# Will this change to a Trainium2 kernel pass its check?

The kernel runs 3 model parts in a row (pe, gru, lumina) on the 8 cores of one Trainium2 chip. It is written with Tile and Bass and kept as a source tree under src/, which a build step joins into one file. The check builds it, runs it in the instruction-level simulator with the race detector on, and compares the outputs with a reference. The source before the change passes.

## The change

~~~diff
--- a/src/common/consts.py
+++ b/src/common/consts.py
@@ -2,10 +2,10 @@
 from src.common.arena import BF, F32
 ALU = mybir.AluOpType
 AX = mybir.AxisListType
-MATS = ("ident", "rot", "head_mean", "pick0", "pick1")
+MATS = ("ident", "rot", "head_mean")
 FOLDS = ("mix2", "mix4")
 PLAN = {
-    "cst": ("D", 0, (128, 5, 128), BF),
+    "cst": ("D", 0, (128, 3, 128), BF),
     "ident32": ("D", 1280, (128, 128), F32),
     "gmix": ("D", 1792, (128, 2, 128), F32),
     "mhalf": ("D", 2816, (128, 16), F32),
@@ -37,12 +37,6 @@
         nc.vector.tensor_scalar(self.rot[:, 0::2], i32[:, 1::2], -1.0, None, ALU.mult)
     def sums(self, nc):
         i32, v = self.ident32, nc.vector
-        for pick in (self.pick0, self.pick1):
-            v.memset(pick[:, 0:32], 0.0)
-        with nc.allow_low_precision("sums of one 1 and zeros"):
-            by16 = i32[:, :].rearrange("p (j m) -> p m j", j=8)
-            for pick, at in ((self.pick0, 0), (self.pick1, 16)):
-                v.tensor_reduce(out=pick[:, at : at + 16], in_=by16, axis=AX.X, op=ALU.add)
         for mix, n in ((self.mix2, 2), (self.mix4, 4)):
             w = 128 // n
             v.tensor_reduce(out=mix[:, 0:w], in_=i32[:, :].rearrange("p (j m) -> p m j", j=n), axis=AX.X, op=ALU.add)
--- a/src/common/exchange.py
+++ b/src/common/exchange.py
@@ -13,21 +13,20 @@
         body()
         n = cc.remote_dma_broadcast_einops(recv, send, remote_sem=cc.sems[0], repeat=pattern)
         return cc.wait_inc(cc.sems[0], n, acquire=[recv], block_collective=hold)
-def publish(tc, sends, wholes, stream="outputs", body=nothing):
-    with tc.collective(replica_groups=ALL, shared_outs=wholes, sems=1, stream=stream) as cc:
-        body()
-        n = 0
-        for recv, send, pattern, sizes in sends:
-            n += cc.remote_dma_broadcast_einops(recv, send, remote_sem=cc.sems[0], repeat=pattern, sizes=sizes)
-        cc.wait_inc(cc.sems[0], n, acquire=wholes)
 class Wire:
     def __init__(self, tc, name):
-        self.name = name
+        self.name, self.n = name, 0
         self.came, self.left = (tc.alloc_semaphore(f"{name}_{x}") for x in ("came", "left"))
-    def send(self, tc, recv, send, **pattern):
-        with tc.tile_critical(name=f"send_{self.name}", done={(self.left, 16): [recv, send]}):
-            tc.nc.gpsimd.remote_dma_broadcast_einops(recv, send, remote_sem=self.came, local_sem=self.left, **pattern)
+    def put(self, nc, recv, send, **pattern):
+        nc.gpsimd.remote_dma_broadcast_einops(recv, send, remote_sem=self.came, local_sem=self.left, **pattern)
+        self.n += 16
+    def send(self, tc, *pairs, **pattern):
+        done = {}
+        with tc.tile_critical(name=f"send_{self.name}", done=done):
+            for recv, send in pairs:
+                self.put(tc.nc, recv, send, **pattern)
+            done[(self.left, self.n)] = list({x.tensor.name: x.tensor.ap() for pair in pairs for x in pair}.values())
     def need(self, *engines):
         for engine in engines:
-            engine.wait_ge(self.came, 16)
+            engine.wait_ge(self.came, self.n)
 
--- a/src/lumina/load.py
+++ b/src/lumina/load.py
@@ -1,3 +1,4 @@
+from concourse import bass
 from src.common import rope
 from src.lumina import config as c
 def cond(nc, t, ins, stream):
@@ -21,7 +22,11 @@
     k["lcs"] = [x for j, name in enumerate(("lumina_cos", "lumina_sin")) for x in rope.load(stream, sp, ins[name], t["lcs"], j, ((0, 2),))]
     return k
 def mlp_down(nc, t, ins, stream):
-    return {"lw_down": [stream.load(nc.sync, t["lw_down"][:, :, :], ins["lumina_w_down"].rearrange("(c p) n -> p c n", p=128))]}
+    w = ins["lumina_w_down"].rearrange("(c p) n -> p c n", p=128)
+    return {"lw_down": [stream.load(nc.sync, t["lw_down"][:, 16 * i : 16 * i + 16, :], w[:, 16 * i : 16 * i + 16, :]) for i in range(2)]}
+def own_mod5(nc, t, every, pid):
+    flat = every.rearrange("r o f -> (r o f)")[5 * c.D : 6 * c.D].unsqueeze(0)
+    nc.sync.dma_start(out=t["lm5row"][:, :], in_=flat[:, bass.ds(pid * 192, 192)])
 def gate_up(nc, t, ins, stream, i):
     name, m = ("gate", "up")[i % 2], i // 2
     w = ins["lumina_w_" + name].rearrange("(c p) n -> p c n", p=128)
@@ -33,6 +38,6 @@
         return [stream.load(nc.sync, t["lw_oa"][:, four, :], w[0:128, four, :])]
     return [stream.load(nc.sync, t["lw_ob"][64 * odd : 64 * odd + 64, :, :], w[128:192, odd::2, :]) for odd in range(2)]
 def rows(nc, t, every, stream):
-    flat = every.rearrange("r o f -> (r o f)")[2 * c.D : 6 * c.D]
-    return {"mod_rows": [stream.load(nc.sync, t["lmods"][:, :, :], flat.rearrange("(j g f) -> g j f", j=4, g=4))]}
+    flat = every.rearrange("r o f -> (r o f)")[2 * c.D : 5 * c.D]
+    return {"mod_rows": [stream.load(nc.sync, t["lmods"][:, 0:3, :], flat.rearrange("(j g f) -> g j f", j=3, g=4))]}
 
--- a/src/lumina/mlp.py
+++ b/src/lumina/mlp.py
@@ -1,52 +1,50 @@
 from concourse import mybir
+from src.common.exchange import Wire
 from src.lumina import config as c
 AF = mybir.ActivationFunctionType
 ALU = mybir.AluOpType
-BLOCKS = range(3)
-def hidden(nc, a, t, s, stream, tk, k, first=0):
+PIECES = range(4)
+def wires(tc):
+    return [Wire(tc, f"hid{j}") for j in PIECES]
+def hidden(nc, a, t, s, stream, tk, k):
     if k == 0:
         for ticket in tk["lw_gu"]:
             stream.need(nc.tensor, ticket)
     u, m = k // 4, k % 4
-    s.sg.wait(nc.tensor, k - first - 1)
-    s.hd.wait(nc.tensor, k - first - 1)
+    s.sg.wait(nc.tensor, k - 1)
+    s.hd.wait(nc.tensor, k - 1)
     for i, name in enumerate(("lw_gate", "lw_up")):
         out = a.bank(2 * (k % 2) + i, 128).rearrange("p (s i) -> p s i", s=8)
         for ch in range(c.K):
             last = nc.tensor.matmul(out, lhsT=t[name][:, ch, 128 * m : 128 * m + 128], rhs=t["lh2_all"][:, :, ch, 16 * u : 16 * u + 16], start=ch == 0, stop=ch == c.K - 1)
         s.pg.up(last)
-def part(t, name, k):
-    return t[name][:, k % 4, 128 * (k // 4) : 128 * (k // 4) + 128]
-def silu(nc, a, t, s, k, first=0):
-    s.pg.wait(nc.scalar, 2 * (k - first) + 1)
-    s.sg.up(nc.scalar.activation(part(t, "lsg", k), a.bank(2 * (k % 2), 128), AF.Silu))
-def multiply(nc, a, t, s, k, first=0):
-    s.sg.wait(nc.vector, k - first + 1)
-    s.pg.wait(nc.vector, 2 * (k - first) + 2)
-    s.hd.up(nc.vector.tensor_tensor(out=part(t, "lhid", k), in0=a.bank(2 * (k % 2) + 1, 128), in1=part(t, "lsg", k), op=ALU.mult))
-def down(nc, a, t, s, stream, tk, u, n, ms=range(4)):
+def gate(t, k):
+    return t["lsg"][:, k % 4, 128 * (k // 4) : 128 * (k // 4) + 128]
+def silu(nc, a, t, s, k):
+    s.pg.wait(nc.scalar, 2 * k + 1)
+    s.sg.up(nc.scalar.activation(gate(t, k), a.bank(2 * (k % 2), 128), AF.Silu))
+def multiply(nc, a, t, s, k):
+    s.sg.wait(nc.vector, k + 1)
+    s.pg.wait(nc.vector, 2 * k + 2)
+    out = t["lhid"][:, k // 2, 128 * (k % 2) : 128 * (k % 2) + 128]
+    s.hd.up(nc.vector.tensor_tensor(out=out, in0=a.bank(2 * (k % 2) + 1, 128), in1=gate(t, k), op=ALU.mult))
+def send(nc, t, s, wire, j):
+    s.hd.wait(nc.gpsimd, 2 * j + 2)
+    wire.put(nc, t["lhid_all"][:, j, :, :], t["lhid"][:, j, :], repeat="R p f -> S p R f")
+def down(nc, a, t, s, stream, tk, wire, j):
     for ticket in tk["lw_down"]:
         stream.need(nc.tensor, ticket)
-    for m in ms:
-        if u == 0:
-            s.hd.wait(nc.tensor, m + 1)
-        last = nc.tensor.matmul(a.bank(4 + n), lhsT=part(t, "lhid", 4 * u + m), rhs=t["lw_down"][:, m, 512 * n : 512 * n + 512], start=m == 0, stop=m == 3)
-    if m == 3:
-        s.pd.up(last)
-def store(nc, a, t, s, u, n):
-    eng = nc.vector if n == 1 else nc.scalar
-    s.pd.wait(eng, n + 1)
-    out = t[f"lps{u}"][:, 512 * n : 512 * n + 512]
-    s.sent.up(nc.vector.tensor_copy(out, a.bank(4 + n)) if n == 1 else nc.scalar.copy(out, a.bank(4 + n)))
-def reduce(nc, a, t, k, s, u):
-    pick = (k.pick0, k.pick1)[u]
-    for g in range(4):
-        last = nc.tensor.matmul(a.bank(2 * u, c.W, rows=slice(32 * g, 32 * g + 32)), lhsT=pick[:, 0:32], rhs=t[f"lpr{u}"][:, c.W * g : c.W * g + c.W], start=True, stop=True, skip_group_check=True)
-    s.pr.up(last)
-def finish(nc, a, t, s, u):
+    wire.need(nc.tensor)
+    for r in range(8):
+        for h in range(2):
+            last = nc.tensor.matmul(a.bank(4 + j // 2, 192), lhsT=t["lhid_all"][:, j, r, 128 * h : 128 * h + 128], rhs=t["lw_down"][:, 4 * r + 2 * (j % 2) + h, :],
+                                    start=j % 2 + r + h == 0, stop=j % 2 + r + h == 9)
+    s.pd.up(last)
+def finish(nc, a, t, s, u, x):
     v = nc.vector
-    s.pr.wait(v, 1)
-    s.yt.up(v.tensor_tensor(out=t["lt32"][:, :], in0=a.bank(2 * u, c.W), in1=t["mod5"][:, :], op=ALU.mult))
-    s.yt.wait(v, 1)
-    s.y.up(v.tensor_tensor(out=t[f"ly{u}"][:, :], in0=t["lxm"][:, :], in1=t["lt32"][:, :], op=ALU.add))
+    s.pd.wait(v, s.pd.count())
+    if u == 0:
+        x.need(v)
+    s.yt.wait(v, s.yt.up(v.tensor_tensor(out=t["lyt"][:, :], in0=a.bank(4 + u, 192), in1=t["lm5"][:, :], op=ALU.mult)))
+    s.y.up(v.tensor_tensor(out=t[f"ly{u}"][:, :], in0=t["lx_all"][:, u, :], in1=t["lyt"][:, :], op=ALU.add))
 
--- a/src/lumina/mod.py
+++ b/src/lumina/mod.py
@@ -48,9 +48,13 @@
 def spread_rows(nc, a, t, s, stream, tk, i):
     for ticket in tk["mod_rows"]:
         stream.need(nc.tensor, ticket)
-    s.mr.wait(nc.tensor, i - 2)
-    s.mp.up(nc.tensor.matmul(a.bank(5 + i % 3, c.W), lhsT=t["lgroup"][:, :], rhs=t["lmods"][:, i, :], start=True, stop=True))
+    s.mp.up(nc.tensor.matmul(a.bank(5 + i, c.W), lhsT=t["lgroup"][:, :], rhs=t["lmods"][:, i, :], start=True, stop=True))
 def store_rows(nc, a, t, s, i):
     s.mp.wait(nc.scalar, i + 1)
-    s.mr.up(nc.scalar.copy(t[f"mod{2 + i}"][:, :], a.bank(5 + i % 3, c.W)))
+    s.mr.up(nc.scalar.copy(t[f"mod{2 + i}"][:, :], a.bank(5 + i, c.W)))
+def spread_own(nc, a, t, s):
+    s.m1.wait(nc.tensor, 1)
+    s.mp.up(nc.tensor.matmul(a.bank(2, 192), lhsT=t["lone"][:, :], rhs=t["lm5row"][:, :], start=True, stop=True))
+    s.mp.wait(nc.scalar, s.mp.count())
+    s.mr.up(nc.scalar.copy(t["lm5"][:, :], a.bank(2, 192)))
 
--- a/src/lumina/out.py
+++ b/src/lumina/out.py
@@ -1,9 +1,9 @@
-from src.common import exchange
+from src.common.first import to_first
 from src.lumina import config as c
-HALF = c.D // 2
+HALF, COLS = c.D // 2, c.D // 8
 def send(tc, t, u, body):
-    sends = [(t[f"lout{u}"][:, c.W * g : c.W * g + c.W], t[f"ly{u}"][32 * g + 16 * u : 32 * g + 16 * u + 16, :], "R i f -> S (R i) f", None) for g in range(4)]
-    exchange.publish(tc, sends, [t[f"lout{u}"][:, :]], body=body)
+    out = t[f"lout{u}"]
+    to_first(tc, [(lambda rank: out[:, COLS * rank : COLS * rank + COLS], t[f"ly{u}"][:, :])], [out[:, :]], f"y2_{u}", body)
 def store(nc, t, out, u, here):
     rows = out.rearrange("(n p) d -> p n d", n=2)
     nc.sync.dma_start(out=rows[:, u, 0:HALF], in_=t[f"lout{u}"][:, 0:HALF], cond=here[0])
--- a/src/lumina/plan.py
+++ b/src/lumina/plan.py
@@ -30,13 +30,15 @@
     "lw_ob": ("A", 24576, (128, 4, 1536), BF),
     "lw_gate": ("B", 0, (128, 12, 512), BF),
     "lw_up": ("B", 12288, (128, 12, 512), BF),
-    "lw_down": ("A", 36864, (128, 4, 1536), BF),
+    "lw_down": ("A", 36864, (128, 32, 192), BF),
+    "lxs": ("A", 49152, (32, 8, 192), F32),
+    "lout1": ("A", 55296, (128, 1536), BF),
     "lmods": ("C", 0, (4, 4, 384), F32),
     "lgroup": ("C", 6144, (4, 128), F32),
+    "lone": ("C", 6656, (1, 128), F32),
     "mod2": ("D", 4096, (128, 384), F32),
     "mod3": ("D", 5632, (128, 384), F32),
     "mod4": ("D", 7168, (128, 384), F32),
-    "mod5": ("D", 8704, (128, 384), F32),
     "lt32": ("D", 10240, (128, 384), F32),
     "lxm": ("D", 11776, (128, 384), F32),
     "lh1": ("D", 15872, (128, 192), BF),
@@ -65,13 +67,13 @@
     "lh2_all": ("B", 30720, (128, 8, 12, 32), BF),
     "lsg": ("B", 36864, (128, 4, 256), F32),
     "lhid": ("B", 40960, (128, 4, 256), BF),
-    "lps0": ("B", 43008, (128, 1536), BF),
-    "lps1": ("B", 46080, (128, 1536), BF),
-    "lpr0": ("B", 49152, (128, 1536), BF),
-    "lpr1": ("B", 52224, (128, 1536), BF),
-    "lout0": ("B", 55296, (128, 1536), BF),
-    "lout1": ("B", 58368, (128, 1536), BF),
-    "ly0": ("B", 64512, (128, 384), BF),
-    "ly1": ("B", 62464, (128, 384), BF),
+    "lhid_all": ("B", 44032, (128, 4, 8, 256), BF),
+    "lout0": ("B", 60416, (128, 1536), BF),
+    "ly0": ("B", 63488, (128, 192), BF),
+    "ly1": ("B", 63872, (128, 192), BF),
+    "lyt": ("B", 64256, (128, 192), F32),
+    "lx_all": ("B", 24576, (128, 2, 192), F32),
+    "lm5": ("B", 26112, (128, 192), F32),
+    "lm5row": ("B", 26880, (1, 192), F32),
 }
 
--- a/src/lumina/proj.py
+++ b/src/lumina/proj.py
@@ -24,4 +24,9 @@
     s.xt.wait(v, 1)
     s.xm.up(v.tensor_tensor(out=t["lxm"][:, :], in0=t["gyl"][:, :], in1=t["lt32"][:, :], op=ALU.add))
     s.xm.wait(v, 1)
+def unfold(nc, t, s):
+    s.xm.wait(nc.scalar, 1)
+    s.rp.wait(nc.scalar, 1)
+    for g in range(4):
+        s.xs.up(nc.scalar.copy(t["lxs"][:, 2 * g : 2 * g + 2, :].rearrange("p s f -> p (s f)"), t["lxm"][32 * g : 32 * g + 32, :]))
 
--- a/src/lumina/sections.py
+++ b/src/lumina/sections.py
@@ -11,7 +11,7 @@
         done[(s.fin.sem, s.fin.n)] = []
 def attend(tc, a, t, k, ins, stream, tk, every, rows):
     nc = tc.nc
-    s = Sems(tc, "la", own="sd yp fin", pe="pj pv ms st2 po pe mp", act="q0 lr rs ex ln rc mr", dve="h2 on vs sq qg tt ro gr rs2")
+    s = Sems(tc, "la", own="sd yp fin", pe="pj pv ms st2 po pe mp", act="q0 lr rs ex ln rc mr", dve="h2 on vs sq qg tt ro gr m1 rs2")
     done = {}
     a.used.clear()
     with tc.tile_critical(name="lumina_attention", done=done):
@@ -31,9 +31,8 @@
             attention.weigh(nc, a, t, s, h)
         gru_out.early(nc, a, t, s)
         s.gr.wait(nc.tensor, 1)
-        for i in range(4):
+        for i in range(3):
             mod.spread_rows(nc, a, t, s, stream, tk, i)
-        warm(nc, a, t, 8, 2)
         nc.scalar.preload_act_table_set("natural_log_exp_and_others")
         for j in range(3):
             qkv.add_bias(nc, a, t, s, j)
@@ -42,11 +41,15 @@
         for i in range(2):
             attention.exponentials(nc, a, t, s, i)
         attention.invert(nc, a, t, s)
-        for i in range(4):
+        for i in range(3):
             mod.store_rows(nc, a, t, s, i)
+        mod.spread_own(nc, a, t, s)
+        s.mr.wait(nc.tensor, 4)
+        warm(nc, a, t, 8, 2)
         s.mr.wait(nc.sync, 4)
         tk["lw_gu"] += [load.gate_up(nc, t, ins, stream, i) for i in (2, 3)]
         s.gr.up(nc.vector.tensor_copy(t["lgroup"][:, :].rearrange("k (g m) -> k g m", g=4), k.ident32[0:4, 0:4].unsqueeze(2).broadcast_to([4, 4, 32])))
+        s.m1.up(nc.vector.memset(t["lone"][:, :], 1.0))
         s.on.up(nc.vector.memset(t["lV"][:, :, :], 1.0))
         nc.vector.memset(t["lsend"][0:64, :, 1, :], 0.0)
         s.on.wait(nc.vector, 1)
@@ -63,7 +66,7 @@
         close(nc, a, s, done, "dve act pe", [(s.sd, ["lsend"]), (s.yp, ["gyp"])], [every])
 def project(tc, a, t, k, ins, stream, tk, heads):
     nc = tc.nc
-    s = Sems(tc, "lo", own="ho fin", pe="pj fm ht", act="rl rp", dve="rb m4 xt xm st fi fo hs hr")
+    s = Sems(tc, "lo", own="ho xs fin", pe="pj fm ht", act="rl rp", dve="rb m4 xt xm st fi fo hs hr")
     done = {}
     a.used.clear()
     with tc.tile_critical(name="lumina_projection", done=done):
@@ -80,52 +83,37 @@
         ln.normalize_second(nc, t, s)
         ln.transpose(nc, a, t, k, s, t["lh2"], 4, 3)
         ln.store(nc, a, t, s, t["lh2_own"][:, :, :], 4, 3)
-        warm(nc, a, t, 20)
-        close(nc, a, s, done, "dve pe act", [(s.ho, ["lh2_own"])])
-def first_tile(tc, a, t, k, stream, tk, rows):
+        proj.unfold(nc, t, s)
+        warm(nc, a, t, 12)
+        close(nc, a, s, done, "dve pe act", [(s.ho, ["lh2_own"]), (s.xs, ["lxs"])])
+def first_tile(tc, a, t, k, stream, tk, rows, pieces, x):
     nc = tc.nc
-    s = Sems(tc, "lm", own="sent hd fin", pe="pg pd", act="sg")
+    s = Sems(tc, "lm", own="hd y fin", pe="pg pd", act="sg", dve="yt")
     done = {}
     a.used.clear()
     with tc.tile_critical(name="lumina_mlp_0", done=done):
-        rows.need(nc.tensor, nc.sync)
-        for i in range(5):
+        rows.need(nc.tensor)
+        for i in range(8):
             mlp.hidden(nc, a, t, s, stream, tk, i)
             mlp.silu(nc, a, t, s, i)
             mlp.multiply(nc, a, t, s, i)
-        for n in mlp.BLOCKS:
-            mlp.down(nc, a, t, s, stream, tk, 0, n)
-            mlp.store(nc, a, t, s, 0, n)
-        close(nc, a, s, done, "dve act pe", [(s.sent, ["lps0"]), (s.hd, [0, 1, "lsg", "lhid"])])
-def second_tile(tc, a, t, k, stream, tk):
+        for j in mlp.PIECES:
+            mlp.send(nc, t, s, pieces[j], j)
+        for j in range(2):
+            mlp.down(nc, a, t, s, stream, tk, pieces[j], j)
+        mlp.finish(nc, a, t, s, 0, x)
+        pieces[3].need(nc.sync)
+        for wire in pieces:
+            done[(wire.left, wire.n)] = []
+        close(nc, a, s, done, "dve act pe", [(s.y, ["ly0"])])
+def second_tile(tc, a, t, k, stream, tk, pieces, x):
     nc = tc.nc
-    s = Sems(tc, "ln", own="hd fin", pe="pg", act="sg")
+    s = Sems(tc, "ln", own="y fin", pe="pd", dve="yt")
     done = {}
     a.used.clear()
     with tc.tile_critical(name="lumina_mlp_1", done=done):
-        for i in range(5, 8):
-            mlp.hidden(nc, a, t, s, stream, tk, i, 5)
-            mlp.silu(nc, a, t, s, i, 5)
-            mlp.multiply(nc, a, t, s, i, 5)
-        close(nc, a, s, done, "dve act pe", [(s.hd, [0, 1, "lsg", "lhid"])])
-def second_down(tc, a, t, k, stream, tk):
-    nc = tc.nc
-    s = Sems(tc, "lq", own="sent fin", pe="pd")
-    done = {}
-    a.used.clear()
-    with tc.tile_critical(name="lumina_mlp_2", done=done):
-        for n in mlp.BLOCKS:
-            mlp.down(nc, a, t, s, stream, tk, 1, n)
-            mlp.store(nc, a, t, s, 1, n)
-        warm(nc, a, t, 8)
-        close(nc, a, s, done, "dve act pe", [(s.sent, ["lps1"])])
-def finish(tc, a, t, k, u):
-    nc = tc.nc
-    s = Sems(tc, f"lf{u}", own="y fin", pe="pr", dve="yt")
-    done = {}
-    a.used.clear()
-    with tc.tile_critical(name=f"lumina_sum_{u}", done=done):
-        mlp.reduce(nc, a, t, k, s, u)
-        mlp.finish(nc, a, t, s, u)
-        close(nc, a, s, done, "dve pe", [(s.y, [f"ly{u}"])])
+        for j in range(2, 4):
+            mlp.down(nc, a, t, s, stream, tk, pieces[j], j)
+        mlp.finish(nc, a, t, s, 1, x)
+        close(nc, a, s, done, "dve pe", [(s.y, ["ly1"])])
 
--- a/src/main.py
+++ b/src/main.py
@@ -1,9 +1,9 @@
 from src.schedule import run
 MESH = ("core_a", "core_b", "hbm")
 def input_shard_spec():
-    cols = {n: (None, MESH) for n in ("pe_w_q", "pe_w_k", "pe_w_v", "lumina_w_mod", "lumina_w_q", "lumina_w_k", "lumina_w_v", "lumina_w_gate", "lumina_w_up")}
+    cols = {n: (None, MESH) for n in ("pe_w_q", "pe_w_k", "pe_w_v", "lumina_w_mod", "lumina_w_q", "lumina_w_k", "lumina_w_v", "lumina_w_gate", "lumina_w_up", "lumina_w_down")}
     vecs = {n: (MESH,) for n in ("pe_b_q", "pe_b_k", "pe_b_v", "lumina_b_mod")}
-    return cols | vecs | {"gru_h0": (MESH, None), "lumina_w_down": (MESH, None)}
+    return cols | vecs | {"gru_h0": (MESH, None)}
 def tile_stack_pe_gru_lumina_kernel(tc, ins, outs):
     run(tc, ins, outs)
 
--- a/src/schedule.py
+++ b/src/schedule.py
@@ -8,7 +8,8 @@
 from src.gru import section as gru_section
 from src.gru.plan import PLAN as GRU_PLAN
 from src.lumina import attention_true_max as l_true_max
-from src.lumina import mod, sections
+from src.lumina import load as l_load
+from src.lumina import mlp, mod, sections
 from src.lumina import out as l_out
 from src.lumina.plan import EARLY as LUMINA_EARLY
 from src.lumina.plan import PLAN as LUMINA_PLAN
@@ -30,7 +31,8 @@
     k.sums(nc)
     tc.no_sync_barrier()
     stream = Stream(tc)
-    rows, heads, rows2 = (exchange.Wire(tc, x) for x in ("rows", "heads", "rows2"))
+    rows, heads, rows2, x = (exchange.Wire(tc, n) for n in ("rows", "heads", "rows2", "x"))
+    pieces = mlp.wires(tc)
     def before_mix():
         tk = front.section(tc, a, t, k, ins, stream)
         tc.no_sync_barrier()
@@ -49,35 +51,33 @@
     tc.no_sync_barrier()
     to_first(tc, pe_out.send_g(t, y0_g), [y0_g[:, :]], "y0_g")
     tc.no_sync_barrier()
-    rows.send(tc, t["hn_all"][:, :, :, :], t["hn_own"][:, :, :], repeat="R p q i -> S p R q i")
+    rows.send(tc, (t["hn_all"][:, :, :, :], t["hn_own"][:, :, :]), repeat="R p q i -> S p R q i")
     tc.no_sync_barrier()
     to_first(tc, pe_out.send_e(t, y0_e), [y0_e[:, :]], "y0_e")
     flag = l_true_max.load_flag(nc, t)
     tc.no_sync_barrier()
     sections.arrive(tc, rows)
+    l_load.own_mod5(nc, t, every, pid)
     pe_out.store(nc, y0_g, outs[0], pid == 0)
     tc.no_sync_barrier()
     sections.attend(tc, a, t, k, ins, stream, tk, every, rows)
     l_true_max.again(tc, a, t, k, flag)
     tc.no_sync_barrier()
-    heads.send(tc, t["lrecv"][:, :, :, :], t["lsend"][:, :, :, :], rearrange="R p S n i -> S p R n i")
+    heads.send(tc, (t["lrecv"][:, :, :, :], t["lsend"][:, :, :, :]), rearrange="R p S n i -> S p R n i")
     tc.no_sync_barrier()
     to_first(tc, gru_out.sends(t, y1), [y1[:, :]], "y1")
     tc.no_sync_barrier()
     sections.project(tc, a, t, k, ins, stream, tk, heads)
     tc.no_sync_barrier()
-    rows2.send(tc, t["lh2_all"][:, :, :, :], t["lh2_own"][:, :, :], repeat="R p q i -> S p R q i")
-    sums = lambda u, body: exchange.scatter(tc, [(t[f"lpr{u}"][:, :], t[f"lps{u}"][:, :])], "R (S i) f -> S (R i) f", body)
-    here = pid == 0, pid_act == 0
-    sums(0, lambda: sections.first_tile(tc, a, t, k, stream, tk, rows2))
+    rows2.send(tc, (t["lh2_all"][:, :, :, :], t["lh2_own"][:, :, :]), repeat="R p q i -> S p R q i")
+    x.send(tc, *((t["lx_all"][:, u, :], t["lxs"][16 * u : 16 * u + 16, :, :]) for u in range(2)), rearrange="R j S f -> S (R j) f")
+    tc.no_sync_barrier()
+    l_out.send(tc, t, 0, lambda: sections.first_tile(tc, a, t, k, stream, tk, rows2, pieces, x))
     tc.no_sync_barrier()
     pe_out.store(nc, y0_e, outs[0], pid == 0)
     nc.sync.dma_start(out=outs[1][:, :], in_=y1[:, :], cond=pid == 0, max_dma_last_dim=4096)
     tc.no_sync_barrier()
-    sections.second_tile(tc, a, t, k, stream, tk)
-    l_out.send(tc, t, 0, lambda: sections.finish(tc, a, t, k, 0))
-    sums(1, lambda: sections.second_down(tc, a, t, k, stream, tk))
-    l_out.send(tc, t, 1, lambda: sections.finish(tc, a, t, k, 1))
+    l_out.send(tc, t, 1, lambda: sections.second_tile(tc, a, t, k, stream, tk, pieces, x))
     for u in range(2):
-        l_out.store(nc, t, outs[2], u, here)
+        l_out.store(nc, t, outs[2], u, (pid == 0, pid_act == 0))
 
~~~

## Review

The diff reorders the end of attend in src/lumina/sections.py: spread_own and a wait on s.mr at 4 now stand before warm, and load.gate_up still waits on s.mr at 4. Which instructions stand before and after these in attend?

~~~text
$ cat -n src/lumina/sections.py | sed -n '1,66p'
1	from src.common.sems import Sems, close
2	from src.common.warm import warm
3	from src.gru import out as gru_out
4	from src.lumina import attention, ln, load, mlp, mod, proj, qkv
5	def arrive(tc, rows):
6	    s = Sems(tc, "lr", own="fin")
7	    done = {}
8	    with tc.tile_critical(name="lumina_rows", done=done):
9	        rows.need(tc.nc.sync)
10	        s.fin.up(tc.nc.sync.drain(fusable=True))
11	        done[(s.fin.sem, s.fin.n)] = []
12	def attend(tc, a, t, k, ins, stream, tk, every, rows):
13	    nc = tc.nc
14	    s = Sems(tc, "la", own="sd yp fin", pe="pj pv ms st2 po pe mp", act="q0 lr rs ex ln rc mr", dve="h2 on vs sq qg tt ro gr rs2")
15	    done = {}
16	    a.used.clear()
17	    with tc.tile_critical(name="lumina_attention", done=done):
18	        tk |= load.rows(nc, t, every, stream)
19	        tk["lw_o"] += load.w_o(nc, t, ins, stream, 2)
20	        tk["lw_gu"].append(load.gate_up(nc, t, ins, stream, 1))
21	        rows.need(nc.tensor)
22	        for j in range(3):
23	            qkv.project(nc, a, t, s, j)
24	        qkv.means_and_turns(nc, a, t, k, s, (0, 1))
25	        qkv.values(nc, a, t, s, 0)
26	        qkv.means_and_turns(nc, a, t, k, s, (2,))
27	        qkv.values(nc, a, t, s, 1)
28	        for h in range(3):
29	            attention.scores(nc, a, t, s, h)
30	        for h in range(3):
31	            attention.weigh(nc, a, t, s, h)
32	        gru_out.early(nc, a, t, s)
33	        s.gr.wait(nc.tensor, 1)
34	        for i in range(4):
35	            mod.spread_rows(nc, a, t, s, stream, tk, i)
36	        warm(nc, a, t, 8, 2)
37	        nc.scalar.preload_act_table_set("natural_log_exp_and_others")
38	        for j in range(3):
39	            qkv.add_bias(nc, a, t, s, j)
40	        qkv.root(nc, a, t, k, s, (0, 1))
41	        qkv.root(nc, a, t, k, s, (2,))
42	        for i in range(2):
43	            attention.exponentials(nc, a, t, s, i)
44	        attention.invert(nc, a, t, s)
45	        for i in range(4):
46	            mod.store_rows(nc, a, t, s, i)
47	        s.mr.wait(nc.sync, 4)
48	        tk["lw_gu"] += [load.gate_up(nc, t, ins, stream, i) for i in (2, 3)]
49	        s.gr.up(nc.vector.tensor_copy(t["lgroup"][:, :].rearrange("k (g m) -> k g m", g=4), k.ident32[0:4, 0:4].unsqueeze(2).broadcast_to([4, 4, 32])))
50	        s.on.up(nc.vector.memset(t["lV"][:, :, :], 1.0))
51	        nc.vector.memset(t["lsend"][0:64, :, 1, :], 0.0)
52	        s.on.wait(nc.vector, 1)
53	        rows.need(nc.vector)
54	        qkv.spread(nc, t, s)
55	        for j in range(3):
56	            qkv.scale_square(nc, t, s, j)
57	        qkv.turn(nc, a, t, s, (0, 1))
58	        qkv.turn(nc, a, t, s, (2,))
59	        for u in range(2):
60	            qkv.store_values(nc, a, t, s, u)
61	        attention.divide(nc, a, t, s)
62	        gru_out.add_early(nc, a, t, s, stream, tk)
63	        close(nc, a, s, done, "dve act pe", [(s.sd, ["lsend"]), (s.yp, ["gyp"])], [every])
64	def project(tc, a, t, k, ins, stream, tk, heads):
65	    nc = tc.nc
66	    s = Sems(tc, "lo", own="ho fin", pe="pj fm ht", act="rl rp", dve="rb m4 xt xm st fi fo hs hr")
~~~

Lines 28-36 of src/lumina/sections.py show attention.scores, attention.weigh and gru_out.early on the way to the rows, so the new write to bank 2 by spread_own follows them in program order; lines 1-66 do not show their banks. Which banks do the calls of src/lumina/attention.py write, and which engine reads each of them?

~~~text
$ cat -n src/lumina/attention.py | sed -n '1,60p'
1	from concourse import mybir
2	from src.common import attend
3	AF = mybir.ActivationFunctionType
4	def heads(t):
5	    r = t["lrope"]
6	    return (r[0:64, 0, :], r[0:64, 1, :]), (r[64:128, 0, :], r[64:128, 1, :]), (r[0:64, 2, :], t["lk2"][:, :])
7	def scores(nc, a, t, s, h):
8	    s.ro.wait(nc.tensor, 1 if h < 2 else 3)
9	    q, keys = heads(t)[h]
10	    for u in range(2):
11	        last = nc.tensor.matmul(a.bank(h, 256, at=256 * u), lhsT=keys[:, 128 * u : 128 * u + 128], rhs=q, start=True, stop=True)
12	    if h:
13	        s.st2.up(last)
14	def exponentials(nc, a, t, s, i):
15	    s.st2.wait(nc.scalar, i + 1)
16	    src, hs = (a.bank(0, 1024), slice(0, 2)) if i == 0 else (a.bank(2), slice(2, 3))
17	    s.ex.up(nc.scalar.activation(t["lP"][:, hs, :, :].rearrange("p h u q -> p (h u q)"), src, AF.Exp, bias=t["lsb"][:, 1:2], scale=t["lsb"][:, 0:1]))
18	def weigh(nc, a, t, s, h):
19	    s.ex.wait(nc.tensor, 1 if h < 2 else 2)
20	    s.vs.wait(nc.tensor, 2)
21	    at = (0, 64, 192)[h]
22	    for u in range(2):
23	        last = nc.tensor.matmul(a.bank(3 + h // 2, 256, at=256 * (h % 2)), lhsT=t["lV"][:, u, at : at + 128], rhs=t["lP"][:, h, u, :], start=u == 0 and h != 1, stop=u == 1, skip_group_check=True)
24	    if h:
25	        s.po.up(last)
26	OUT = ((3, 0, slice(0, 64), slice(64, 128), 0), (3, 256, slice(64, 128), slice(0, 64), 0), (4, 0, slice(64, 128), slice(0, 64), 1))
27	def invert(nc, a, t, s):
28	    for i, hs in enumerate(((0, 1), (2,))):
29	        s.po.wait(nc.scalar, i + 1)
30	        for h in hs:
31	            bank, at, p, sums, slot = OUT[h]
32	            s.ln.up(attend.log_sums(nc, a.bank(bank, 256, rows=sums, at=at), t["lrc"][p, slot, :]))
33	        s.ln.wait(nc.scalar, s.ln.count())
34	        rc = t["lrc"][:, 0, :] if i == 0 else t["lrc"][64:128, 1, :]
35	        s.rc.up(attend.inverse(nc, rc))
36	def divide(nc, a, t, s):
37	    for h, (bank, at, p, _, slot) in enumerate(OUT):
38	        s.rc.wait(nc.vector, 1 if h < 2 else 2)
39	        cut = lambda x: x.rearrange("p (r i) -> p r i", r=8)
40	        s.sd.up(attend.weigh(nc, t["lsend"][p, :, slot, :], cut(a.bank(bank, 256, rows=p, at=at)), cut(t["lrc"][p, slot, :])))
~~~

Bank 2 holds the scores of head 2; the ACT reads it in exponentials, and weigh at line 19 makes the PE wait for s.ex at 2 before head 2, so spread_own follows that read. The diff places lm5row, lx_all, lm5, lhid_all, lout0, lxs, lout1 and lone at new offsets. Which tiles of src/lumina/plan.py share those bytes?

~~~text
$ cat -n src/lumina/plan.py | sed -n '1,78p'
1	from src.common.arena import BF, F32, I32
2	EARLY = {
3	    "w_mod": ("A", 0, (128, 12, 1152), BF),
4	    "modv": ("D", 14336, (65, 384), F32),
5	    "bmod": ("D", 64512, (65, 384), BF),
6	    "lvrow": ("D", 18688, (12, 128), BF),
7	    "condb": ("D", 18944, (128, 12), BF),
8	    "lwraw": ("C", 0, (128, 3, 12, 192), BF),
9	    "lgrow": ("C", 13824, (3, 128), BF),
10	    "lcs": ("C", 14080, (128, 2, 2, 32), BF),
11	    "lcsdup": ("C", 14336, (128, 2, 2, 128), BF),
12	    "modrow": ("D", 42112, (4, 768), F32),
13	    "cosL": ("C", 15872, (128, 256), BF),
14	    "sinL": ("D", 18944, (128, 256), BF),
15	    "scaleT": ("D", 15392, (128, 12), F32),
16	    "modb": ("D", 15680, (128, 12), BF),
17	    "lbias": ("D", 3904, (128, 16), F32),
18	    "lgv": ("D", 3968, (128, 4), F32),
19	    "lraw": ("D", 4000, (128, 12), F32),
20	    "lmv": ("D", 4064, (128, 4), F32),
21	    "lbv": ("D", 64512, (1, 192), BF),
22	    "lgp": ("D", 64256, (1, 128), BF),
23	    "lgs": ("D", 3008, (1, 4), BF),
24	    "lsb": ("D", 2944, (128, 4), F32),
25	    "lflag": ("D", 2976, (1, 1), I32),
26	    "lwqkv": ("D", 31744, (128, 6, 576), BF),
27	}
28	PLAN = {
29	    "lw_oa": ("A", 0, (128, 8, 1536), BF),
30	    "lw_ob": ("A", 24576, (128, 4, 1536), BF),
31	    "lw_gate": ("B", 0, (128, 12, 512), BF),
32	    "lw_up": ("B", 12288, (128, 12, 512), BF),
33	    "lw_down": ("A", 36864, (128, 4, 1536), BF),
34	    "lmods": ("C", 0, (4, 4, 384), F32),
35	    "lgroup": ("C", 6144, (4, 128), F32),
36	    "mod2": ("D", 4096, (128, 384), F32),
37	    "mod3": ("D", 5632, (128, 384), F32),
38	    "mod4": ("D", 7168, (128, 384), F32),
39	    "mod5": ("D", 8704, (128, 384), F32),
40	    "lt32": ("D", 10240, (128, 384), F32),
41	    "lxm": ("D", 11776, (128, 384), F32),
42	    "lh1": ("D", 15872, (128, 192), BF),
43	    "hn_own": ("D", 27520, (128, 6, 32), BF),
44	    "hn_all": ("D", 22528, (128, 8, 6, 32), BF),
45	    "hn2": ("A", 37248, (128, 6, 256), BF),
46	    "lqg": ("A", 40320, (128, 3, 256), BF),
47	    "lsq": ("A", 41856, (128, 3, 256), BF),
48	    "lq0": ("A", 43392, (128, 3, 256), BF),
49	    "lrs": ("A", 44928, (128, 3, 256), BF),
50	    "ltmp": ("A", 46464, (128, 3, 256), BF),
51	    "lrope": ("A", 48000, (128, 3, 256), BF),
52	    "lk2": ("A", 49536, (64, 256), BF),
53	    "lV": ("A", 50048, (128, 2, 320), BF),
54	    "lP": ("A", 51328, (128, 3, 2, 256), BF),
55	    "lln": ("A", 60416, (128, 768), F32),
56	    "lnmx": ("A", 54400, (128, 4), BF),
57	    "lnmT": ("A", 54432, (128, 256), BF),
58	    "lrc": ("A", 54944, (128, 3, 256), F32),
59	    "lsend": ("A", 58016, (128, 8, 2, 32), BF),
60	    "lrecv": ("B", 43008, (128, 8, 2, 32), BF),
61	    "lrb": ("A", 60064, (128, 4, 32), BF),
62	    "lmodh": ("B", 27648, (128, 384), F32),
63	    "lh2": ("B", 29184, (128, 384), BF),
64	    "lh2_own": ("B", 29952, (128, 12, 32), BF),
65	    "lh2_all": ("B", 30720, (128, 8, 12, 32), BF),
66	    "lsg": ("B", 36864, (128, 4, 256), F32),
67	    "lhid": ("B", 40960, (128, 4, 256), BF),
68	    "lps0": ("B", 43008, (128, 1536), BF),
69	    "lps1": ("B", 46080, (128, 1536), BF),
70	    "lpr0": ("B", 49152, (128, 1536), BF),
71	    "lpr1": ("B", 52224, (128, 1536), BF),
72	    "lout0": ("B", 55296, (128, 1536), BF),
73	    "lout1": ("B", 58368, (128, 1536), BF),
74	    "ly0": ("B", 64512, (128, 384), BF),
75	    "ly1": ("B", 62464, (128, 384), BF),
76	}
~~~

The diff lays lxs and lout1 at A 49152 and 55296, lhid_all at B 44032 and lx_all, lm5 and lm5row at B 24576 to 27648. The plan in src/lumina is only one plan; src/schedule.py imports GRU_PLAN too. Which entries of all plans in src/ place tiles in regions A, B and C, and at which offsets?

~~~text
$ grep -rnE '\("[ABC]", *[0-9]+,' src
src/pe/plan.py:3:    "x": ("A", 0, (128, 10, 1024), BF),
src/pe/plan.py:4:    "hT": ("A", 20480, (128, 8, 1280), BF),
src/pe/plan.py:5:    "wraw": ("A", 40960, (128, 3, 8, 128), BF),
src/pe/plan.py:6:    "wqkv": ("A", 47104, (128, 3, 8, 128), BF),
src/pe/plan.py:7:    "hrow0": ("A", 53248, (128, 1024), BF),
src/pe/plan.py:8:    "hrow1": ("A", 55296, (128, 1024), BF),
src/pe/plan.py:10:    "qk0": ("A", 57344, (128, 2, 1280), BF),
src/pe/plan.py:11:    "csrow": ("A", 62464, (128, 2, 10, 32), BF),
src/pe/plan.py:12:    "w_down": ("A", 0, (128, 32, 1024), BF),
src/pe/plan.py:13:    "w_up0": ("B", 0, (128, 8, 2048), BF),
src/pe/plan.py:14:    "w_up1": ("B", 32768, (128, 8, 2048), BF),
src/pe/plan.py:15:    "w_o": ("C", 0, (128, 8, 1024), BF),
src/gru/plan.py:3:    "w_in": ("B", 0, (128, 6, 2304), BF),
src/gru/plan.py:4:    "w_back": ("B", 27648, (128, 6, 2304), BF),
src/gru/plan.py:5:    "gw_o": ("B", 55296, (128, 6, 768), BF),
src/lumina/plan.py:3:    "w_mod": ("A", 0, (128, 12, 1152), BF),
src/lumina/plan.py:8:    "lwraw": ("C", 0, (128, 3, 12, 192), BF),
src/lumina/plan.py:9:    "lgrow": ("C", 13824, (3, 128), BF),
src/lumina/plan.py:10:    "lcs": ("C", 14080, (128, 2, 2, 32), BF),
src/lumina/plan.py:11:    "lcsdup": ("C", 14336, (128, 2, 2, 128), BF),
src/lumina/plan.py:13:    "cosL": ("C", 15872, (128, 256), BF),
src/lumina/plan.py:29:    "lw_oa": ("A", 0, (128, 8, 1536), BF),
src/lumina/plan.py:30:    "lw_ob": ("A", 24576, (128, 4, 1536), BF),
src/lumina/plan.py:31:    "lw_gate": ("B", 0, (128, 12, 512), BF),
src/lumina/plan.py:32:    "lw_up": ("B", 12288, (128, 12, 512), BF),
src/lumina/plan.py:33:    "lw_down": ("A", 36864, (128, 4, 1536), BF),
src/lumina/plan.py:34:    "lmods": ("C", 0, (4, 4, 384), F32),
src/lumina/plan.py:35:    "lgroup": ("C", 6144, (4, 128), F32),
src/lumina/plan.py:45:    "hn2": ("A", 37248, (128, 6, 256), BF),
src/lumina/plan.py:46:    "lqg": ("A", 40320, (128, 3, 256), BF),
src/lumina/plan.py:47:    "lsq": ("A", 41856, (128, 3, 256), BF),
src/lumina/plan.py:48:    "lq0": ("A", 43392, (128, 3, 256), BF),
src/lumina/plan.py:49:    "lrs": ("A", 44928, (128, 3, 256), BF),
src/lumina/plan.py:50:    "ltmp": ("A", 46464, (128, 3, 256), BF),
src/lumina/plan.py:51:    "lrope": ("A", 48000, (128, 3, 256), BF),
src/lumina/plan.py:52:    "lk2": ("A", 49536, (64, 256), BF),
src/lumina/plan.py:53:    "lV": ("A", 50048, (128, 2, 320), BF),
src/lumina/plan.py:54:    "lP": ("A", 51328, (128, 3, 2, 256), BF),
src/lumina/plan.py:55:    "lln": ("A", 60416, (128, 768), F32),
src/lumina/plan.py:56:    "lnmx": ("A", 54400, (128, 4), BF),
(59 lines in all)
~~~

The plan shows w_in of src/gru/plan.py over B 0 to 27648, thus over lx_all, lm5 and lm5row, gw_o over part of lhid_all, and attention tiles of A under lxs and lout1; those lines do not show lifetimes. The diff calls a.bank with counts 192 and c.W. How does src/common/arena.py form banks and placed tiles, and does it order aliasing tiles?

~~~text
$ cat -n src/common/arena.py | sed -n '1,70p'
1	from concourse import mybir
2	BF = mybir.dt.bfloat16
3	F32 = mybir.dt.float32
4	I32 = mybir.dt.int32
5	SIZE = {BF: 2, F32: 4, I32: 4}
6	REGIONS = {"A": (0, 65536), "B": (65536, 65536), "C": (131072, 16384), "D": (147456, 65344)}
7	TOTAL = 212800
8	BANK = 512
9	class Tensors(dict):
10	    def __init__(self, used):
11	        super().__init__()
12	        self.used = used
13	    def __getitem__(self, name):
14	        self.used.add(name)
15	        return super().__getitem__(name)
16	class Arena:
17	    def __init__(self, nc):
18	        self.nc = nc
19	        base = -(-nc.sbuf_base // 32) * 32
20	        self.slab = nc.alloc_sbuf_tensor("arena_slab", [128, TOTAL], mybir.dt.uint8)
21	        self.base = base
22	        self.pairs = [nc.alloc_psum_tensor(f"banks{2 * i}{2 * i + 1}", [128, 2 * BANK], F32) for i in range(4)]
23	        self.used = set()
24	        self.t = Tensors(self.used)
25	    def place(self, plan):
26	        for name, (region, offset, shape, dtype) in plan.items():
27	            start, room = REGIONS[region]
28	            size = SIZE[dtype]
29	            for n in shape[1:]:
30	                size *= n
31	            assert offset % 32 == 0 and offset + size <= room, (name, offset, size, room)
32	            assert name not in self.t, name
33	            self.t[name] = self.nc.alloc_sbuf_tensor_at(name, list(shape), dtype, offset=self.base + start + offset)
34	        return self.t
35	    def bank(self, i, cols=BANK, rows=slice(0, 128), at=0):
36	        start = BANK * (i % 2) + at
37	        assert start + cols <= 2 * BANK
38	        self.used.add(i // 2)
39	        return self.pairs[i // 2][rows, start : start + cols]
40	    def bank_bf(self, i, cols=2 * BANK, rows=slice(0, 128), at=0):
41	        return self.bank(i, cols // 2, rows, at // 2).bitcast(BF)
42	    def whole(self, *names):
43	        out = []
44	        for n in names:
45	            x = self.pairs[n] if isinstance(n, int) else dict.__getitem__(self.t, n)
46	            out.append(x[tuple(slice(None) for _ in x.shape)])
47	        return out
48	    def touched(self, *but):
49	        names = [n for n in self.used if n not in but]
50	        return self.whole(*sorted(names, key=str))
~~~

Arena.place checks bounds but not overlap, and bank notes a pair; old code put warm(nc, a, t, 8, 2) after gru_out.early, while the new one puts the matmul of spread_own into bank 2. Which banks does the code in src/lumina name, so that bank 2 might still hold a result that is read later?

~~~text
$ grep -rnE 'def (early|add_early|warm|again|means_and_turns|root|add_bias|turn|values|store_values|unfold|residual|mlp_down)\(|bank(_bf)?\([^)]|mlp_down\(|\.pairs' src/lumina
src/lumina/proj.py:17:            last = nc.tensor.matmul(a.bank(0, c.W, rows=slice(32 * g, 32 * g + 32)), lhsT=left, rhs=w[:, c.W * g : c.W * g + c.W], start=i == 0, stop=i == 11, skip_group_check=True)
src/lumina/proj.py:23:    s.xt.up(v.tensor_tensor(out=t["lt32"][:, :], in0=a.bank(0, c.W), in1=t["mod2"][:, :], op=ALU.mult))
src/lumina/sections.py:73:        tk |= load.mlp_down(nc, t, ins, stream)
src/lumina/tables.py:13:            last = rope.transpose(nc, t["lcsdup"], j, n, 2, n, k.ident, a.bank(2, 256, at=256 * j))
src/lumina/tables.py:19:        last = nc.vector.tensor_copy(dst, a.bank(2, 256, at=256 * j).rearrange("p (m s i) -> p s m i", m=2, s=8))
src/lumina/mlp.py:14:        out = a.bank(2 * (k % 2) + i, 128).rearrange("p (s i) -> p s i", s=8)
src/lumina/mlp.py:22:    s.sg.up(nc.scalar.activation(part(t, "lsg", k), a.bank(2 * (k % 2), 128), AF.Silu))
src/lumina/mlp.py:26:    s.hd.up(nc.vector.tensor_tensor(out=part(t, "lhid", k), in0=a.bank(2 * (k % 2) + 1, 128), in1=part(t, "lsg", k), op=ALU.mult))
src/lumina/mlp.py:33:        last = nc.tensor.matmul(a.bank(4 + n), lhsT=part(t, "lhid", 4 * u + m), rhs=t["lw_down"][:, m, 512 * n : 512 * n + 512], start=m == 0, stop=m == 3)
src/lumina/mlp.py:40:    s.sent.up(nc.vector.tensor_copy(out, a.bank(4 + n)) if n == 1 else nc.scalar.copy(out, a.bank(4 + n)))
src/lumina/mlp.py:44:        last = nc.tensor.matmul(a.bank(2 * u, c.W, rows=slice(32 * g, 32 * g + 32)), lhsT=pick[:, 0:32], rhs=t[f"lpr{u}"][:, c.W * g : c.W * g + c.W], start=True, stop=True, skip_group_check=True)
src/lumina/mlp.py:49:    s.yt.up(v.tensor_tensor(out=t["lt32"][:, :], in0=a.bank(2 * u, c.W), in1=t["mod5"][:, :], op=ALU.mult))
src/lumina/bound.py:18:    s.lp.up(nc.tensor.matmul(a.bank(0, 1, at=120), lhsT=t["ones"][0:1, :], rhs=t["lgs"][:, 2:3], start=True, stop=True))
src/lumina/bound.py:22:    s.lb.wait(v, s.lb.up(v.tensor_copy(sb[:, 2:3], a.bank(0, 1, at=120))))
src/lumina/attention_true_max.py:8:def again(tc, a, t, k, flag):
src/lumina/attention_true_max.py:15:        ps = a.bank(0, 256)
src/lumina/attention_true_max.py:19:        row = a.bank_bf(1, 128, rows=slice(0, 1))
src/lumina/attention_true_max.py:23:        ps = a.bank(2, 256)
src/lumina/attention_true_max.py:30:        nc.tensor.matmul(a.bank(bank, 256, at=at), lhsT=t["lV"][:, u, v : v + 128], rhs=t["lP"][:, h, u, :], start=u == 0, stop=u == 1)
src/lumina/attention_true_max.py:32:    nc.vector.reciprocal(rc, a.bank(bank, 256, rows=sums, at=at))
src/lumina/attention_true_max.py:34:    attend.weigh(nc, t["lsend"][out, :, slot, :], cut(a.bank(bank, 256, rows=out, at=at)), cut(rc))
src/lumina/mod.py:9:    s.qt.up(nc.tensor.transpose(a.bank_bf(6, 12), t["lvrow"][:, :], k.ident[0:12, 0:12]))
src/lumina/mod.py:12:    s.qs.up(nc.scalar.activation(t["condb"][:, :], a.bank_bf(6, 12), AF.Silu))
src/lumina/mod.py:17:            last = nc.tensor.matmul(a.bank(7, c.W, rows=slice(32 * n, 32 * n + 1)), lhsT=t["condb"][:, ch : ch + 1], rhs=t["w_mod"][:, ch, c.W * n : c.W * n + c.W], start=ch == 0, stop=False)
src/lumina/mod.py:22:        last = nc.tensor.matmul(a.bank(7, c.W, rows=row), lhsT=t["ones"][row, 0:1], rhs=t["bmod"][row, :], start=False, stop=True)
src/lumina/mod.py:28:        s.mv.up(nc.scalar.copy(t["modv"][row, :], a.bank(7, c.W, rows=row)))
src/lumina/mod.py:40:        last = nc.tensor.transpose(a.bank(0, 4, at=4 * q), chunks[:, q, :], k.ident32[0:4, 0:4])
src/lumina/mod.py:44:    ps = a.bank(0, 4 * c.K1).rearrange("p (q n h) -> p n h q", q=c.K1, n=2)
src/lumina/mod.py:52:    s.mp.up(nc.tensor.matmul(a.bank(5 + i % 3, c.W), lhsT=t["lgroup"][:, :], rhs=t["lmods"][:, i, :], start=True, stop=True))
src/lumina/mod.py:55:    s.mr.up(nc.scalar.copy(t[f"mod{2 + i}"][:, :], a.bank(5 + i % 3, c.W)))
src/lumina/fold.py:9:    s.gt.up(nc.tensor.transpose(a.bank_bf(0, 4, at=160)[:, 0:3], t["lgrow"][:, :], k.ident[0:3, 0:3]))
src/lumina/fold.py:18:            last = nc.tensor.matmul(a.bank(4, 1, rows=slice(p, p + m), at=100 + col), lhsT=weight(t, ch, at, m), rhs=t["modb"][:, ch : ch + 1], start=ch == 0, stop=ch == c.K - 1, skip_group_check=True)
src/lumina/fold.py:20:        last = nc.tensor.matmul(a.bank(4, 192, rows=slice(0, 1), at=256), lhsT=t["modb"][:, ch : ch + 1], rhs=weight(t, ch, 384, 192), start=ch == 0, stop=ch == c.K - 1, skip_group_check=True)
src/lumina/fold.py:24:    nc.vector.tensor_copy(t["lgv"][:, 0:3], a.bank_bf(0, 4, at=160)[:, 0:3])
src/lumina/fold.py:26:    nc.vector.tensor_copy(t["lbias"][:, 0:3], a.bank(4, 3, at=100))
src/lumina/fold.py:27:    return nc.vector.tensor_copy(t["lbv"][:, :], a.bank(4, 192, rows=slice(0, 1), at=256))
src/lumina/ln.py:15:    s.fm.up(norm.fold_mix(nc, a.bank(bank, 2), k.mix4, t["lmv"][:, 0:2]))
src/lumina/ln.py:18:    s.fo.up(nc.vector.tensor_copy(t["lmv"][:, 0:2], a.bank(bank, 2)))
src/lumina/ln.py:29:def turn(nc, s, out, h):
src/lumina/ln.py:42:        last = nc.tensor.transpose(a.bank_bf(bank, w, at=w * j), h[0:w, 128 * j : 128 * j + 128], k.ident[0:w, 0:w])
(61 lines in all)
~~~

Outside src/lumina, src/gru/out.py is imported by src/lumina/sections.py and holds early and add_early, which stand on either side of the new matmul in attend. Which bank does early fill, and which engine reads it, after which wait?

~~~text
$ cat -n src/gru/out.py | sed -n '1,60p'
1	from concourse import mybir
2	from src.common.arena import BF
3	from src.gru import config as c
4	ALU = mybir.AluOpType
5	HALVES = ((0, 512, 0), (512, 256, 1))
6	def early(nc, a, t, s):
7	    for at, w, bank in HALVES:
8	        for q in range(c.K):
9	            last = nc.tensor.matmul(a.bank(bank, w, rows=slice(0, 64)), lhsT=t["gst"][:, q, 0:64], rhs=t["gw_o"][:, q, at : at + w], start=q == 0, stop=q == c.K - 1)
10	        s.pe.up(last)
11	def last(nc, a, t, s, stream, tk):
12	    for ticket in tk["gw_o"]:
13	        stream.need(nc.tensor, ticket)
14	    s.r.wait(nc.tensor, c.STEPS)
15	    for q in range(c.K):
16	        s.hm.wait(nc.tensor, 2 * c.STEPS + 1 + q // 3)
17	        for g in range(c.FOLD):
18	            last = nc.tensor.matmul(a.bank(0, c.W, rows=slice(32 * g, 32 * g + 32)), lhsT=t["gst"][:, q, 64:96], rhs=t["gw_o"][:, q, c.W * g : c.W * g + c.W], start=q == 0, stop=q == c.K - 1, skip_group_check=True)
19	    s.pl.up(last)
20	def unfold(nc, a, t, s):
21	    s.yl.wait(nc.tensor, 1)
22	    for half in range(2):
23	        last = nc.tensor.matmul(a.bank(3, c.W, at=c.W * half), lhsT=t["gpick"][:, half, :], rhs=t["gy4"][:, :], start=True, stop=True, skip_group_check=True)
24	    s.pu.up(last)
25	def picks(nc, t, k, s):
26	    for half in range(2):
27	        pick = k.ident.rearrange("p (j b i) -> p j b i", j=2, b=2)[:, :, half, :]
28	        s.se.up(nc.vector.tensor_copy(t["gpick"][:, half, :].rearrange("p (d j i) -> p d j i", d=2, j=2), pick.unsqueeze(1).broadcast_to([128, 2, 2, 32])))
29	def store_unfolded(nc, a, t, s):
30	    s.pu.wait(nc.scalar, 1)
31	    s.yu.up(nc.scalar.copy(t["gyl"][:, :], a.bank(3, 2 * c.W)))
32	def residual(nc, t, s, stream, tk):
33	    v = nc.vector
34	    for ticket in tk["gb4"] + tk["gx4"]:
35	        stream.need(v, ticket)
36	    s.rs.up(v.tensor_tensor(out=t["gx4"][:, :], in0=t["gx4"][:, :], in1=t["gb4"][:, :], op=ALU.add))
37	def add_early(nc, a, t, s, stream, tk):
38	    v = nc.vector
39	    for ticket in tk["gb_o"]:
40	        stream.need(v, ticket)
41	    s.rs2.wait(v, s.rs2.up(v.tensor_tensor(out=t["gyp"][:, :], in0=t["y_g"][0:64, 0:768], in1=t["gb_o"][:, :], op=ALU.add)))
42	    for i, (at, w, bank) in enumerate(HALVES):
43	        s.pe.wait(nc.vector, i + 1)
44	        s.yp.up(nc.vector.tensor_tensor(out=t["gyp"][:, at : at + w], in0=a.bank(bank, w, rows=slice(0, 64)), in1=t["gyp"][:, at : at + w], op=ALU.add))
45	def add_last(nc, a, t, s):
46	    s.pl.wait(nc.vector, 1)
47	    s.rs.wait(nc.vector, 1)
48	    s.yl.up(nc.vector.tensor_tensor(out=t["gy4"][:, :], in0=a.bank(0, c.W), in1=t["gx4"][:, :], op=ALU.add))
49	def buffer(nc):
50	    return nc.dram_tensor("y1_all", [c.STEPS * 128, c.D], BF)
51	def sends(t, buf):
52	    rows = buf[:, :].rearrange("(t r i) f -> r t i f", t=c.STEPS, r=8)
53	    out = [(lambda rank: rows[rank, 0:4], t["gyp"][:, :])]
54	    for g in range(2):
55	        cols = slice(2 * c.W * g, 2 * c.W * g + 2 * c.W)
56	        out.append((lambda rank, cols=cols: rows[rank, 4:6, :, cols], t["gyl"][32 * g : 32 * g + 32, :]))
57	    return out
~~~

Lines 5-10 and 42-44 of src/gru/out.py show early filling banks 0 and 1 and DVE reading them, so early and add_early leave bank 2 alone; the grep for warm was run on src/lumina alone. src/lumina/out.py now calls to_first, imported from src/common/first.py, with a body. How does it order each remote write to lout on core 0?

~~~text
$ cat -n src/common/first.py | sed -n '1,50p'
1	from concourse import mybir
2	from concourse.libnrt import get_dma_mask_from_physical, logical_to_physical_core_id
3	from concourse.replica_groups import CoreAddress
4	from src.common.exchange import ALL, nothing
5	CORES, NODE = 8, 128
6	def route(core):
7	    rank = core % CORES
8	    there = logical_to_physical_core_id(core - rank, 0)
9	    return rank, CoreAddress.from_physical(there), get_dma_mask_from_physical(logical_to_physical_core_id(core, 0), there)
10	def to_first(tc, sends, wholes, stream, body=nothing):
11	    total = len(sends) * sum(bin(route(core)[2]).count("1") for core in range(CORES))
12	    with tc.collective(replica_groups=ALL, shared_outs=wholes, sems=1, stream=stream) as cc:
13	        body()
14	        for arm in tc.SwitchCoreId([mybir.EngineType.Pool], n=NODE):
15	            rank, first, mask = route(arm.logical)
16	            for place, source in sends:
17	                cc.remote_dma(place(rank), source, remote_sem=cc.sems[0], pid=first.pnc, routing_id=first.rid, dma_engine_mask=mask)
18	            if rank == 0:
19	                cc.wait_inc(cc.sems[0], total, acquire=wholes)
~~~

Lines 10-19 of src/common/first.py put body before the Pool switch and let rank 0 wait for the total over its shared lout; the reservation itself sits in tc.collective, which those lines do not show. The diff drops pick0, pick1, mod5 and publish, counts on s.rp in unfold, and adds wires. Where do these names remain, and who allocates semaphores?

~~~text
$ grep -rnE 'pick[01]|mod5|publish\(|s\.rp\b|alloc_semaphore|def (count|up|wait|close|rsqrt)\b|\.xm\b|"gyl"|lxm|def (unload|need|load)\(|clear\(|no_op|touched' src
src/pe/mlp.py:8:def up(nc, a, t, s, stream, tk, m):
src/pe/mlp.py:36:    s.xm.wait(nc.vector, 2)
src/pe/front.py:95:    a.used.clear()
src/pe/ln_m.py:95:        s.xm.up(v.tensor_tensor(out=t["xT"][:, cut, :], in0=a.bank(6 + half, 384).rearrange("p (c r) -> p c r", c=4), in1=shift, op=ALU.add))
src/pe/mlp_section.py:12:    a.used.clear()
src/pe/back.py:10:    a.used.clear()
src/pe/qkv.py:18:def count(turns, engine, ops, m):
src/gru/section.py:16:    a.used.clear()
src/gru/plan.py:27:    "gyl": ("D", 14336, (128, 384), BF),
src/gru/out.py:31:    s.yu.up(nc.scalar.copy(t["gyl"][:, :], a.bank(3, 2 * c.W)))
src/gru/out.py:56:        out.append((lambda rank, cols=cols: rows[rank, 4:6, :, cols], t["gyl"][32 * g : 32 * g + 32, :]))
src/common/arena.py:48:    def touched(self, *but):
src/common/stream.py:7:    def load(self, queue, out, in_):
src/common/stream.py:12:            self.rings[key] = [0, [self.tc.alloc_semaphore(f"load_{name}_{i}") for i in range(depth)]]
src/common/stream.py:20:    def need(self, engine, ticket):
src/common/consts.py:5:MATS = ("ident", "rot", "head_mean", "pick0", "pick1")
src/common/consts.py:40:        for pick in (self.pick0, self.pick1):
src/common/consts.py:44:            for pick, at in ((self.pick0, 0), (self.pick1, 16)):
src/common/rope.py:1:def load(stream, queue, source, csrow, j, blocks):
src/common/exchange.py:16:def publish(tc, sends, wholes, stream="outputs", body=nothing):
src/common/exchange.py:26:        self.came, self.left = (tc.alloc_semaphore(f"{name}_{x}") for x in ("came", "left"))
src/common/exchange.py:30:    def need(self, *engines):
src/common/sems.py:4:        self.sem = tc.alloc_semaphore(name)
src/common/sems.py:10:    def count(self):
src/common/sems.py:12:    def up(self, inst, by=1):
src/common/sems.py:16:    def wait(self, engine, value):
src/common/sems.py:26:        cls.banks.clear()
src/common/sems.py:37:def close(nc, a, s, done, engines, early=(), dram=(), most=None, late=()):
src/common/sems.py:42:        done[(most.sem, most.n)] = a.touched(*named, *late)
src/common/sems.py:45:    done[(s.fin.sem, s.fin.n)] = (a.whole(*late) if most else a.touched(*named)) + list(dram)
src/build.py:158:def load(name):
src/lumina/proj.py:25:    s.xm.up(v.tensor_tensor(out=t["lxm"][:, :], in0=t["gyl"][:, :], in1=t["lt32"][:, :], op=ALU.add))
src/lumina/proj.py:26:    s.xm.wait(v, 1)
src/lumina/sections.py:16:    a.used.clear()
src/lumina/sections.py:68:    a.used.clear()
src/lumina/sections.py:76:        ln.stats(nc, t, s, t["lxm"][:, :])
src/lumina/sections.py:89:    a.used.clear()
src/lumina/sections.py:104:    a.used.clear()
src/lumina/sections.py:115:    a.used.clear()
src/lumina/sections.py:126:    a.used.clear()
(50 lines in all)
~~~

The same names lead to the definition of Sems and close in src/common/sems.py, which src/lumina/sections.py imports at line 1, and the new close calls give xs and y there while dropping the hd entry. What does close make each engine raise, and which tiles does it release at fin?

~~~text
$ cat -n src/common/sems.py | sed -n '1,70p'
1	ENGINES = {"pe": "tensor", "act": "scalar", "dve": "vector", "pool": "gpsimd"}
2	class Sem:
3	    def __init__(self, tc, name):
4	        self.sem = tc.alloc_semaphore(name)
5	        self.n = self.base = 0
6	        self.seen = {}
7	    def rebase(self):
8	        self.base = self.n
9	        return self
10	    def count(self):
11	        return self.n - self.base
12	    def up(self, inst, by=1):
13	        inst.then_inc(self.sem, by)
14	        self.n += by
15	        return self.count()
16	    def wait(self, engine, value):
17	        key = str(engine.engine)
18	        value += self.base
19	        if value > self.base and value > self.seen.get(key, 0):
20	            engine.wait_ge(self.sem, value)
21	            self.seen[key] = value
22	class Sems:
23	    banks = {}
24	    @classmethod
25	    def start(cls):
26	        cls.banks.clear()
27	    def __init__(self, tc, section, own="", **by_engine):
28	        for name in own.split():
29	            setattr(self, name, Sem(tc, f"{section}_{name}"))
30	        for engine, names in by_engine.items():
31	            bank = self.banks.setdefault(engine, [])
32	            for i, name in enumerate(names.split()):
33	                if i == len(bank):
34	                    bank.append(Sem(tc, f"{engine}_{i}"))
35	                assert not hasattr(self, name), name
36	                setattr(self, name, bank[i].rebase())
37	def close(nc, a, s, done, engines, early=(), dram=(), most=None, late=()):
38	    named = [n for _, names in early for n in names]
39	    for sem, names in early:
40	        done[(sem.sem, sem.n)] = a.whole(*names)
41	    if most:
42	        done[(most.sem, most.n)] = a.touched(*named, *late)
43	    for e in engines.split():
44	        s.fin.up(getattr(nc, ENGINES[e]).drain(fusable=True))
45	    done[(s.fin.sem, s.fin.n)] = (a.whole(*late) if most else a.touched(*named)) + list(dram)
~~~

Sems rebases one counter per engine index and close releases touched tiles at fin after drains; no line with s.rp was shown. New code uses pid in bass.ds on the sync queue and waits on s.rp in unfold. Which lines define pid, use dynamic slices, or read w_in, own_mod5's old bytes?

~~~text
$ grep -rnE '\bpid\b|bass\.ds|\brp\b|t\["w_in"\]|every =|lV"\]\[:, :, :\]|rows\.send|def warm|a\.bank\(bank|cc\.sems' src
src/pe/mlp.py:58:            last = nc.tensor.matmul(a.bank(bank, rows=slice(64 * n, 64 * n + 64)), lhsT=t["ones"][0:1, 0:64], rhs=t[x][:, 512 * n : 512 * n + 512], start=bank == 1, stop=True, skip_group_check=True)
src/pe/attention_true_max.py:44:                nc.tensor.matmul(a.bank(bank, Q, at=Q * h), lhsT=t["V"][:, j, 64 * h : 64 * h + 128], rhs=p[:, 512 * h + Q * kt : 512 * h + Q * kt + Q],
src/pe/attention_true_max.py:48:        nc.vector.reciprocal(rc, a.bank(bank, Q, rows=head(1 - h), at=Q * h))
src/pe/attention_true_max.py:50:        attend.weigh(nc, out, cut(a.bank(bank, Q, rows=head(h), at=Q * h)), cut(rc))
src/pe/attention.py:63:        s.cl.up(v.tensor_scalar(cl[head(h)], a.bank(bank, Q, rows=head(1 - h), at=Q * h), FLOOR, None, ALU.max))
src/pe/attention.py:79:        s.nd.up(attend.weigh(nc, out, cut(a.bank(bank, Q, rows=head(h), at=Q * h)), cut(rc[head(h)])))
src/pe/load.py:18:    pid = nc.gpsimd.partition_id()
src/pe/load.py:21:        nc.gpsimd.dma_start(out=t["xo_g"][16 * s : 16 * s + 16, :], in_=g[s, bass.ds(pid * 16, 16), :])
src/pe/load.py:23:        nc.gpsimd.dma_start(out=t["xo_e"][64 * n : 64 * n + 64, :], in_=ins["pe_x"][bass.ds(pid * 64, 64), 512 * n : 512 * n + 512])
src/gru/drive.py:19:        last = pe.matmul(out, lhsT=t["gxT"][:, q, :], rhs=t["w_in"][:, q, at : at + BLOCK], start=q == 0, stop=q == c.K - 1)
src/gru/section.py:14:    s = Sems(tc, "g", own="ho yg fin", pe="pb pr pz pn pl pu dn fm bt yr", act="r z n da rl rp yu", dve="dv h t1 t2 zh on hb hm yl fy y st fi fo hr rs lf lw")
src/gru/load.py:7:    return {"w_in": [stream.load(nc.sync, t["w_in"][:, 3 * m : 3 * m + 3, :], w[:, 3 * m : 3 * m + 3, :]) for m in range(2)]}
src/gru/out.py:9:            last = nc.tensor.matmul(a.bank(bank, w, rows=slice(0, 64)), lhsT=t["gst"][:, q, 0:64], rhs=t["gw_o"][:, q, at : at + w], start=q == 0, stop=q == c.K - 1)
src/gru/out.py:44:        s.yp.up(nc.vector.tensor_tensor(out=t["gyp"][:, at : at + w], in0=a.bank(bank, w, rows=slice(0, 64)), in1=t["gyp"][:, at : at + w], op=ALU.add))
src/schedule.py:38:        pid = nc.sync.partition_id()
src/schedule.py:41:        return tk, (pid, nc.scalar.partition_id())
src/schedule.py:42:    tk, (pid, pid_act) = exchange.scatter(tc, [(t["recv"][:, :, :], t["send"][:, :, :])], body=before_mix)
src/schedule.py:44:    every = mod.gather(tc, t)
src/schedule.py:52:    rows.send(tc, t["hn_all"][:, :, :, :], t["hn_own"][:, :, :], repeat="R p q i -> S p R q i")
src/schedule.py:58:    pe_out.store(nc, y0_g, outs[0], pid == 0)
src/schedule.py:71:    here = pid == 0, pid_act == 0
src/schedule.py:74:    pe_out.store(nc, y0_e, outs[0], pid == 0)
src/schedule.py:75:    nc.sync.dma_start(out=outs[1][:, :], in_=y1[:, :], cond=pid == 0, max_dma_last_dim=4096)
src/common/first.py:17:                cc.remote_dma(place(rank), source, remote_sem=cc.sems[0], pid=first.pnc, routing_id=first.rid, dma_engine_mask=mask)
src/common/first.py:19:                cc.wait_inc(cc.sems[0], total, acquire=wholes)
src/common/warm.py:1:def warm(nc, a, t, n, bank=7, times=4):
src/common/warm.py:4:        nc.tensor.matmul(a.bank(bank, 128 * times).rearrange("p (n c) -> p n c", n=times), lhsT=t["ones"][:, :], rhs=ones, start=True, stop=True)
src/common/exchange.py:7:        for (recv, send), sem in zip(pairs, cc.sems):
src/common/exchange.py:14:        n = cc.remote_dma_broadcast_einops(recv, send, remote_sem=cc.sems[0], repeat=pattern)
src/common/exchange.py:15:        return cc.wait_inc(cc.sems[0], n, acquire=[recv], block_collective=hold)
src/common/exchange.py:21:            n += cc.remote_dma_broadcast_einops(recv, send, remote_sem=cc.sems[0], repeat=pattern, sizes=sizes)
src/common/exchange.py:22:        cc.wait_inc(cc.sems[0], n, acquire=wholes)
src/lumina/sections.py:50:        s.on.up(nc.vector.memset(t["lV"][:, :, :], 1.0))
src/lumina/sections.py:66:    s = Sems(tc, "lo", own="ho fin", pe="pj fm ht", act="rl rp", dve="rb m4 xt xm st fi fo hs hr")
src/lumina/attention_true_max.py:30:        nc.tensor.matmul(a.bank(bank, 256, at=at), lhsT=t["lV"][:, u, v : v + 128], rhs=t["lP"][:, h, u, :], start=u == 0, stop=u == 1)
src/lumina/attention_true_max.py:32:    nc.vector.reciprocal(rc, a.bank(bank, 256, rows=sums, at=at))
src/lumina/attention_true_max.py:34:    attend.weigh(nc, t["lsend"][out, :, slot, :], cut(a.bank(bank, 256, rows=out, at=at)), cut(rc))
src/lumina/mod.py:30:    every = tc.nc.dram_tensor("mod_all", [8, 3, c.W], F32)
src/lumina/ln.py:15:    s.fm.up(norm.fold_mix(nc, a.bank(bank, 2), k.mix4, t["lmv"][:, 0:2]))
src/lumina/ln.py:18:    s.fo.up(nc.vector.tensor_copy(t["lmv"][:, 0:2], a.bank(bank, 2)))
(45 lines in all)
~~~

Schedule line 38 takes pid from nc.sync, so the dynamic slice on the sync queue fits, and src/lumina/mod.py line 30 sizes mod_all at 8 by 3 by c.W; lines raising rp were not shown and stay open. Does lib/concourse order a write by own_mod5 after readers of overlapping placed bytes such as w_in, and how does it define the remote broadcast?

~~~text
$ grep -rnE 'overlap|def remote_dma_broadcast_einops|def ap\(self|def tile_critical|def alloc_sbuf_tensor_at' lib/concourse
(library or docs, not printed)
~~~

Whether Tile orders overlapping placed bytes, and the increments of one broadcast, both remain open, as does the line that raises s.rp. The lifetimes of the aliased tiles and the reservation in tc.collective were not shown either. Does the changed kernel pass?

## Verdict

1. The change splits lumina_w_down by columns, broadcasts hidden pieces, and sends rows and outputs directly. It replaces the partial-sum scatter.
2. Bank 2 in attend: attention.py lines 14-19 make the PE wait for s.ex at 2 after the ACT read the scores. gru/out.py line 7 uses banks 0 and 1. invert and divide read banks 3 and 4; arena.py lines 35-39 put bank 3 at column 512 of the same pair, so no bytes are shared. The new wait for s.mr at 4 holds back warm, which writes bank 2.
3. Rows: three rows take banks 5, 6 and 7, so the dropped wait guarded only reuse of bank 5.
4. Memory: lx_all, lm5 and lm5row end at B 27648, inside w_in; lhid_all starts at B 44032, where lrecv ends. lout1 meets lsend at A 58016, but remote output writes follow every core's heads exchange. Ordering of own_mod5 after w_in readers through Tile is open; the arrive wait likely covers it.
5. Counts: sems.py lines 32-36 keep each shared counter with one engine; x waits for the total of both puts. Sixteen per put and the raise of s.rp are open, likely as before.
6. Values: chunk 4r+2(j%2)+h matches lhid, and start and stop meet sums 0 and 9.
7. The open points weigh less than the closed ones, so it likely passes.

Forecast: passes.

## The check

~~~text
tile_stack_pe_gru_lumina.py: 49 modules, 2284 lines
Relative error of output 0 in the simulator: 3.136e-03
Relative error of output 1 in the simulator: 4.383e-03
Relative error of output 2 in the simulator: 4.836e-03
1 passed
~~~

## What the pass rests on

The check passed, with output 2 at a relative error of 4.836e-03. The line s.mr.wait(nc.tensor, 4) before warm in attend looks like the single guard of bank 2 between spread_own and warm. How many columns does warm write, from which column, and does it wait for anything itself?

~~~text
$ cat -n src/common/warm.py | sed -n '1,10p'
1	def warm(nc, a, t, n, bank=7, times=4):
2	    ones = t["ones"][:, :].unsqueeze(1).broadcast_to([128, times, 128])
3	    for _ in range(n):
4	        nc.tensor.matmul(a.bank(bank, 128 * times).rearrange("p (n c) -> p n c", n=times), lhsT=t["ones"][:, :], rhs=ones, start=True, stop=True)
~~~

The same wait stands in attend of the changed src/lumina/sections.py. How do the lines around spread_own, the wait and warm stand now, and does any later PE instruction of attend follow them?

~~~text
$ cat -n src/lumina/sections.py | sed -n '28,68p'
28	        for h in range(3):
29	            attention.scores(nc, a, t, s, h)
30	        for h in range(3):
31	            attention.weigh(nc, a, t, s, h)
32	        gru_out.early(nc, a, t, s)
33	        s.gr.wait(nc.tensor, 1)
34	        for i in range(3):
35	            mod.spread_rows(nc, a, t, s, stream, tk, i)
36	        nc.scalar.preload_act_table_set("natural_log_exp_and_others")
37	        for j in range(3):
38	            qkv.add_bias(nc, a, t, s, j)
39	        qkv.root(nc, a, t, k, s, (0, 1))
40	        qkv.root(nc, a, t, k, s, (2,))
41	        for i in range(2):
42	            attention.exponentials(nc, a, t, s, i)
43	        attention.invert(nc, a, t, s)
44	        for i in range(3):
45	            mod.store_rows(nc, a, t, s, i)
46	        mod.spread_own(nc, a, t, s)
47	        s.mr.wait(nc.tensor, 4)
48	        warm(nc, a, t, 8, 2)
49	        s.mr.wait(nc.sync, 4)
50	        tk["lw_gu"] += [load.gate_up(nc, t, ins, stream, i) for i in (2, 3)]
51	        s.gr.up(nc.vector.tensor_copy(t["lgroup"][:, :].rearrange("k (g m) -> k g m", g=4), k.ident32[0:4, 0:4].unsqueeze(2).broadcast_to([4, 4, 32])))
52	        s.m1.up(nc.vector.memset(t["lone"][:, :], 1.0))
53	        s.on.up(nc.vector.memset(t["lV"][:, :, :], 1.0))
54	        nc.vector.memset(t["lsend"][0:64, :, 1, :], 0.0)
55	        s.on.wait(nc.vector, 1)
56	        rows.need(nc.vector)
57	        qkv.spread(nc, t, s)
58	        for j in range(3):
59	            qkv.scale_square(nc, t, s, j)
60	        qkv.turn(nc, a, t, s, (0, 1))
61	        qkv.turn(nc, a, t, s, (2,))
62	        for u in range(2):
63	            qkv.store_values(nc, a, t, s, u)
64	        attention.divide(nc, a, t, s)
65	        gru_out.add_early(nc, a, t, s, stream, tk)
66	        close(nc, a, s, done, "dve act pe", [(s.sd, ["lsend"]), (s.yp, ["gyp"])], [every])
67	def project(tc, a, t, k, ins, stream, tk, heads):
68	    nc = tc.nc
~~~

Lines 1-4 of src/common/warm.py write 512 columns from the start of bank 2 and wait for nothing; line 47 of src/lumina/sections.py is the wait before them, and after warm the close at line 66, which is given pe, still issues a PE drain. Does taking just line 47 away let the race detector report bank 2?

Line 47 of src/lumina/sections.py makes the PE wait until the ACT has copied the modulation row of spread_own out of bank 2 into lm5, since store_rows raises s.mr to 3 and that copy to 4. warm then overwrites columns 0 to 511 of bank 2, which cover the 192 columns of that row. Without line 47 the PE runs from the spread_own matmul straight into warm, with nothing ordering its writes against the read by the ACT. The race detector should likely report the two accesses to that PSUM pair.

~~~diff
--- a/src/lumina/sections.py
+++ b/src/lumina/sections.py
@@ -44,7 +44,6 @@
         for i in range(3):
             mod.store_rows(nc, a, t, s, i)
         mod.spread_own(nc, a, t, s)
-        s.mr.wait(nc.tensor, 4)
         warm(nc, a, t, 8, 2)
         s.mr.wait(nc.sync, 4)
         tk["lw_gu"] += [load.gate_up(nc, t, ins, stream, i) for i in (2, 3)]
~~~

Data race: the race detector likely stops the run with RaceCondition between a warm matmul of the PE writing bank 2 and the scalar copy of the ACT from bank 2 into lm5.

~~~text
tile_stack_pe_gru_lumina.py: 49 modules, 2283 lines
E   concourse.bass_interp.WorkerRaceCondition: Worker process crashed during simulation: 1 (exit code 1), 2 (exit code 1), 3 (exit code 1), 4 (exit code 1), 5 (exit code 1), 6 (exit code 1), 7 (exit code 1), 8 (exit code 1)
E   Worker 1 raised bass_rust.PsumBankConflict: PSUM bank conflict (core 0): Activation READ(banks23) and the earlier PE WRITE(banks23) both use PSUM bank 2, partitions 0-31, and nothing orders them: the earlier instruction is PE instruction #1962 and engine Activation is only synchronized with PE instructions through #1961. Two engines may not access one 2048-byte PSUM bank within the same 32-partition quadrant at the same time, reads included and whether or not their bytes overlap (here partitions 0-127 on PE and 0-127 on Activation): the bank is one single-ported RAM per partition and the hardware does not arbitrate. On trn2 the NEFF runs to completion and NRT reports TRAINIUM_NC_ERROR_TYPE_PSUM_COLLISION (NRT_EXEC_COMPLETED_WITH_ERR, code 1004), a colliding read can return corrupted data and a colliding Activation or DVE write is mostly dropped; measured for every pairing of a PE write, an Activation read or write and a DVE read or write in one block, clean across quadrants and across banks. Order the two with a semaphore wait, or put them on different banks. (neuron-cc's schedul
E   Prior Instruction I-4533 :  PE Matmult out=[dt.float32@banks23_set:[[1024, 128], [1, 512]]] in=[dt.bfloat16@timed_kernel/ones_160_set:[[128, 128], [0, 4], [1, 128]], dt.bfloat16@timed_kernel/ones_160_set:[[128, 128], [1, 128]]] start_tensor_calc=True stop_tensor_calc=True tile_size=(128, 128) tile_position=(0, 0)  layer=timed_kernel
E   Current Instruction I-4532 : ACT TensorCopy wait:S[pe_6]>=15 out=[dt.float32@timed_kernel/lm5_266_set:[[192, 128], [1, 192]]] in=[dt.float32@banks23_set:[[1024, 128], [1, 192]]]  update:S[act_6]++1 layer=timed_kernel
E   Prior WRITE AP: PhysicalAccessPattern(ap=[[1024, 128], [1, 512]], offset=0, dtype=dt.float32, dynamic_ap_info=None, memref='banks23', memsetref='banks23_set', shape_register=None, bass_ap=None)
E   Current READ AP: PhysicalAccessPattern(ap=[[1024, 128], [1, 192]], offset=0, dtype=dt.float32, dynamic_ap_info=None, memref='banks23', memsetref='banks23_set', shape_register=None, bass_ap=None)
E   Prior Instruction Traceback:
E     File "test_sim_stack_pe_gru_lumina.py", line 1161, in test_tile_stack_pe_gru_lumina
E       _rtest()
E     File "test_sim_stack_pe_gru_lumina.py", line 867, in test_tile_stack_pe_gru_lumina
E       _ret = tile_stack_pe_gru_lumina_kernel(tc, ins, outs)
E     File "src/main.py:8, in tile_stack_pe_gru_lumina_kernel
E       schedule__run(tc, ins, outs)
E     File "src/schedule.py:63, in schedule__run
E       lumina_sections__attend(tc, a, t, k, ins, stream, tk, every, rows)
E     File "src/lumina/sections.py:47, in lumina_sections__attend
E       common_warm__warm(nc, a, t, 8, 2)
E     File "src/common/warm.py:4, in common_warm__warm
E       nc.tensor.matmul(a.bank(bank, 128 * times).rearrange("p (n c) -> p n c", n=times), lhsT=t["ones"][:, :], rhs=ones, start=True, stop=True)
E   Current Instruction Traceback:
E     File "test_sim_stack_pe_gru_lumina.py", line 1161, in test_tile_stack_pe_gru_lumina
E       _rtest()
E     File "test_sim_stack_pe_gru_lumina.py", line 867, in test_tile_stack_pe_gru_lumina
E       _ret = tile_stack_pe_gru_lumina_kernel(tc, ins, outs)
E     File "src/main.py:8, in tile_stack_pe_gru_lumina_kernel
E       schedule__run(tc, ins, outs)
E     File "src/schedule.py:63, in schedule__run
E       lumina_sections__attend(tc, a, t, k, ins, stream, tk, every, rows)
E     File "src/lumina/sections.py:46, in lumina_sections__attend
E       lumina_mod__spread_own(nc, a, t, s)
E     File "src/lumina/mod.py:59, in lumina_mod__spread_own
E       s.mr.up(nc.scalar.copy(t["lm5"][:, :], a.bank(2, 192)))
E   (The other workers' errors are in this exception's `raised`, and on stderr.)
1 failed
~~~

## Why

In attend of src/lumina/sections.py, the PE writes bank 2 in spread_own and the ACT copies it into lm5, raising s.mr to 4. Line 47 holds the PE at s.mr 4 before warm overwrites that bank. With only line 47 removed, worker 1 raised PsumBankConflict, under WorkerRaceCondition, between a warm matmul and this copy, with nothing ordering the two. The runs do not isolate the new tile offsets, the wires or the semaphore counts, so the pass as a whole is not explained by this wait alone.

In these versions, warm on bank 2 in attend held where the PE had first waited for the ACT's preceding read of that bank (s.ex at 2 before the change, s.mr at 4 after it), and failed where the s.mr wait was removed.

Read before the verdict: src/lumina/sections.py:1-66, src/lumina/attention.py:1-60, src/lumina/plan.py:1-78, src/common/arena.py:1-70, src/gru/out.py:1-60, src/common/first.py:1-50, src/common/sems.py:1-70.
